# Will this change to a Trainium2 kernel pass its check?

The kernel runs 3 model parts in a row (stable3, qwenmoe, mobilellm) on the 8 cores of one Trainium2 chip. It is written with Tile and Bass and kept as a source tree under src/, which a build step joins into one file. The check builds it, runs it in the instruction-level simulator with the race detector on, and compares the outputs with a reference. The source before the change passes.

## The change

~~~diff
--- a/src/common/stream.py
+++ b/src/common/stream.py
@@ -17,20 +17,10 @@
 def pieces(rows, steps, source):
     for lo, hi in zip(steps, steps[1:]):
         yield hi - lo, rows, lambda ins, lo=lo, hi=hi: source(ins)[:, lo:hi]
-def mix(main, side):
-    main, side = ([(load, i) for load in loads for i in range(len(load.pieces))] for loads in (main, side))
-    placed = 0
-    for k, piece in enumerate(main):
-        while placed * len(main) < len(side) * k:
-            yield side[placed]
-            placed += 1
-        if k == len(main) - 1:
-            yield from side[placed:]
-        yield piece
 class Stream:
-    def __init__(self, cx, order):
+    def __init__(self, cx, loads):
         self.cx, self.tiles = cx, {}
-        self.order = [pair for x in order for pair in ([x] if isinstance(x, tuple) else [(x, i) for i in range(len(x.pieces))])]
+        self.order = [(load, i) for load in loads for i in range(len(load.pieces))]
         self.sems = [cx.tc.alloc_semaphore(f"stream{i}") for i in range(SEMS)]
         self.next, self.live, self.head, self.started = 0, [], 0, []
         self.advance()
--- a/src/mobilellm/plan.py
+++ b/src/mobilellm/plan.py
@@ -91,7 +91,7 @@
 def qkv_loads():
     yield Load("m.k", (KV * E,), _head("w_k"))
     yield Load("m.v", (KV * E,), _head("w_v"))
-    yield Load("m.q", (Q,), _head("w_q", 2))
+    yield Load("m.q", (Q,), _head("w_q", 4))
 def value_loads():
     yield Load("m.vals", (SLOTS * E,), pieces(128, [0, 4, GROUPS], _cache("v")))
 def out_loads():
@@ -100,7 +100,7 @@
         (1, 64, lambda ins: ins["mobilellm_w_o"][512:576, :].unsqueeze(1)),
     ])
 def mlp_loads():
-    yield Load("m.gate", (HID,), pieces(128, [0, 3, 6, J], _rows("w_gate")))
-    yield Load("m.up", (HID,), pieces(128, [0, 3, 6, J], _rows("w_up")))
+    yield Load("m.gate", (HID,), pieces(128, [0, J], _rows("w_gate")))
+    yield Load("m.up", (HID,), pieces(128, [0, 5, J], _rows("w_up")))
     yield Load("m.down", (D,), pieces(128, range(M + 1), lambda ins: ins["mobilellm_w_down"][:, :].rearrange("(c p) d -> p c d", p=128)))
 
--- a/src/qwenmoe/plan.py
+++ b/src/qwenmoe/plan.py
@@ -47,9 +47,8 @@
             def half(ins, h, name=name, e=e):
                 w = ins[f"qwenmoe_w_{name}"][e] if e < ROUTED else ins[f"qwenmoe_w_s{name[0]}"][:, :]
                 return w.rearrange("(h p j) f -> h p j f", h=2, j=HALF)[h]
-            steps = [0, 4, HALF] if e < 2 else [0, HALF]
             yield Load(f"q.{name}{e}", (F,), [
-                piece for h in range(2) for piece in pieces(128, steps, lambda ins, half=half, h=h: half(ins, h))
+                piece for h in range(2) for piece in pieces(128, [0, HALF], lambda ins, half=half, h=h: half(ins, h))
             ])
 def down_loads(part, experts):
     lo, hi = PARTS[part]
--- a/src/schedule.py
+++ b/src/schedule.py
@@ -3,7 +3,7 @@
 from src.common import consts, tables
 from src.common.arena import Arena
 from src.common.exchange import Exchange
-from src.common.stream import Stream, mix
+from src.common.stream import Stream
 from src.common.warm import warm
 from src.mobilellm import attend as m_attend
 from src.mobilellm import config as m_config
@@ -32,16 +32,20 @@
     yield from s_plan.gate_up_loads()
     yield from s_plan.down_loads("a")
     yield from s_plan.down_loads("b")
-    yield from gate_up([0])
-    yield from mix(gate_up([1, 2]), down("a", [0, 1]))
-    yield from mix(gate_up([3]), down("a", [2]))
-    yield from down("a", [3])
+    yield from gate_up([0, 1])
+    yield from down("a", [0])
+    yield from gate_up([2])
+    yield from down("a", [1])
+    yield from gate_up([3])
+    yield from down("a", [2, 3])
     yield from m_plan.key_loads()
     yield from m_plan.qkv_loads()
-    yield from mix([*m_plan.value_loads(), *m_plan.out_loads()], down("b", [0]))
-    *gate_and_up, last = m_plan.mlp_loads()
-    yield from mix([*s_plan.down_loads("c"), *gate_and_up], down("b", [1, 2, 3]))
-    yield last
+    yield from down("b", [0])
+    yield from m_plan.value_loads()
+    yield from m_plan.out_loads()
+    yield from down("b", [1, 2, 3])
+    yield from s_plan.down_loads("c")
+    yield from m_plan.mlp_loads()
 assert {s_config.EPS, q_config.EPS, m_config.EPS} == {consts.EPS}
 def start_stream(cx):
     cx.x1_slots, cx.x1 = {}, {}
@@ -78,12 +82,11 @@
     ("m.values", m_attend.values),
     ("m.oproj", m_oproj.oproj),
     ("x3", m_oproj.share),
+    ("q.downb", partial(q_down.down_b, e=1), partial(q_down.down_b, e=2), q_down.finish_b),
+    ("y1", q_output.send_rest),
     ("s.downc", partial(s_output.send, part="c")),
-    ("q.downb1", partial(q_down.down_b, e=1), partial(q_down.down_b, e=2)),
     ("x3.take", m_oproj.take),
     ("m.mlp", m_mlp.norm, tables.silu),
-    ("q.downb", q_down.finish_b),
-    ("y1", q_output.send_rest),
     ("m.gateup", m_mlp.gateup),
     ("y1.sum", q_output.sum_rest),
     ("m.down", m_mlp.down),
--- a/src/stable3/config.py
+++ b/src/stable3/config.py
@@ -4,7 +4,7 @@
 FULL, REST = divmod(F, 128)
 CHUNKS = FULL + 1
 ROWS = [128] * FULL + [REST]
-LOADS = [[0, 4], [4, 12], [12, 16, 18, 20]]
+LOADS = [[0, 4], [4, 12], [12, 16, 20]]
 PARTS = {"a": (0, 1024), "b": (1024, 2048), "c": (2048, 2560)}
 DOWN_STEPS = [0, 2, 4, 5, 6]
 ALL = ("core_a", "core_b", "hbm")
~~~

## Review

The diff rewrites the constructor of Stream in src/common/stream.py and drops mix. This look opens that file to ask how the load order turns into memory, DMA triggers and semaphores, and what a piece waits for before it is started.

~~~text
$ cat -n src/common/stream.py | sed -n '1,80p'
1	from src.common.arena import RING
2	from src.common.base import BF
3	from src.common.order import after
4	SEMS = 8
5	WINDOW = 2_400_000
6	class Load:
7	    def __init__(self, name, inner, pieces):
8	        self.name, self.inner, self.pieces = name, tuple(inner), list(pieces)
9	    def bytes_of(self, count):
10	        n = 2 * count
11	        for d in self.inner:
12	            n *= d
13	        return -(-n // 32) * 32
14	    @property
15	    def bytes(self):
16	        return sum(self.bytes_of(count) for count, _, _ in self.pieces)
17	def pieces(rows, steps, source):
18	    for lo, hi in zip(steps, steps[1:]):
19	        yield hi - lo, rows, lambda ins, lo=lo, hi=hi: source(ins)[:, lo:hi]
20	def mix(main, side):
21	    main, side = ([(load, i) for load in loads for i in range(len(load.pieces))] for loads in (main, side))
22	    placed = 0
23	    for k, piece in enumerate(main):
24	        while placed * len(main) < len(side) * k:
25	            yield side[placed]
26	            placed += 1
27	        if k == len(main) - 1:
28	            yield from side[placed:]
29	        yield piece
30	class Stream:
31	    def __init__(self, cx, order):
32	        self.cx, self.tiles = cx, {}
33	        self.order = [pair for x in order for pair in ([x] if isinstance(x, tuple) else [(x, i) for i in range(len(x.pieces))])]
34	        self.sems = [cx.tc.alloc_semaphore(f"stream{i}") for i in range(SEMS)]
35	        self.next, self.live, self.head, self.started = 0, [], 0, []
36	        self.advance()
37	    def fits(self, start, size):
38	        return all(start + size <= a or b <= start for a, b, _ in self.live)
39	    def advance(self):
40	        while self.next < len(self.order):
41	            load, i = self.order[self.next]
42	            if i == 0:
43	                start = self.head if self.head + load.bytes <= RING else 0
44	                if not self.fits(start, load.bytes):
45	                    return
46	                self.live.append((start, start + load.bytes, load.name))
47	                self.head, self.tiles[load.name], load.at = start + load.bytes, [], start
48	            self.tiles[load.name].append(self.start(load, i))
49	            self.next += 1
50	    def start(self, load, i):
51	        cx, sem = self.cx, self.sems[len(self.started) % SEMS]
52	        count, parts, source = load.pieces[i]
53	        at, load.at = load.at, load.at + load.bytes_of(count)
54	        tile = cx.arena.ring(f"{load.name}_{i}", (count, *load.inner), BF, at, parts)
55	        with cx.tc.tile_critical(done={(sem, 16): [tile]}, name=f"load {load.name} {i}") as section:
56	            cx.nc.sync.dma_start(out=tile[:], in_=source(cx.ins)).then_inc(sem, 16)
57	        under_way = 0
58	        for earlier, size in reversed(self.started):
59	            if under_way >= WINDOW:
60	                after(cx, section, earlier, "at most WINDOW bytes under way")
61	                break
62	            under_way += size
63	        self.started.append((section, parts * load.bytes_of(count)))
64	        return tile, count
65	    def all(self, *names):
66	        for name in names:
67	            self.check(name)
68	        return [tile for name in names for tile, _ in self.tiles[name]]
69	    def at(self, name, index):
70	        self.check(name)
71	        for tile, count in self.tiles[name]:
72	            if index < count:
73	                return tile[:, index]
74	            index -= count
75	        raise IndexError(name)
76	    def check(self, name):
77	        whole = not any(load.name == name for load, _ in self.order[self.next :])
78	        assert name in self.tiles and whole, f"{name} is not loaded yet; live: {[n for _, _, n in self.live]}"
79	    def retire(self, *names):
80	        for name in names:
~~~

Stream.advance lays pieces in a ring and stops when a load does not fit; start picks semaphore len(started) % 8 and orders a load after one about WINDOW bytes earlier. From the order in the diff, this look at src/schedule.py asks what the order of steps is.

~~~text
$ cat -n src/schedule.py | sed -n '1,80p'
1	from contextlib import ExitStack
2	from functools import partial
3	from src.common import consts, tables
4	from src.common.arena import Arena
5	from src.common.exchange import Exchange
6	from src.common.stream import Stream, mix
7	from src.common.warm import warm
8	from src.mobilellm import attend as m_attend
9	from src.mobilellm import config as m_config
10	from src.mobilellm import mlp as m_mlp
11	from src.mobilellm import oproj as m_oproj
12	from src.mobilellm import output as m_output
13	from src.mobilellm import plan as m_plan
14	from src.mobilellm import prepare as m_prepare
15	from src.mobilellm import qkv as m_qkv
16	from src.qwenmoe import config as q_config
17	from src.qwenmoe import down as q_down
18	from src.qwenmoe import gateup as q_gateup
19	from src.qwenmoe import norm as q_norm
20	from src.qwenmoe import output as q_output
21	from src.qwenmoe import plan as q_plan
22	from src.stable3 import config as s_config
23	from src.stable3 import gateup as s_gateup
24	from src.stable3 import norm as s_norm
25	from src.stable3 import output as s_output
26	from src.stable3 import plan as s_plan
27	class Context:
28	    def __init__(self, tc, ins, outs):
29	        self.tc, self.nc, self.ins, self.outs = tc, tc.nc, ins, outs
30	def loads():
31	    gate_up, down = q_plan.gate_up_loads, q_plan.down_loads
32	    yield from s_plan.gate_up_loads()
33	    yield from s_plan.down_loads("a")
34	    yield from s_plan.down_loads("b")
35	    yield from gate_up([0])
36	    yield from mix(gate_up([1, 2]), down("a", [0, 1]))
37	    yield from mix(gate_up([3]), down("a", [2]))
38	    yield from down("a", [3])
39	    yield from m_plan.key_loads()
40	    yield from m_plan.qkv_loads()
41	    yield from mix([*m_plan.value_loads(), *m_plan.out_loads()], down("b", [0]))
42	    *gate_and_up, last = m_plan.mlp_loads()
43	    yield from mix([*s_plan.down_loads("c"), *gate_and_up], down("b", [1, 2, 3]))
44	    yield last
45	assert {s_config.EPS, q_config.EPS, m_config.EPS} == {consts.EPS}
46	def start_stream(cx):
47	    cx.x1_slots, cx.x1 = {}, {}
48	    cx.stream = Stream(cx, loads())
49	def open_exchange(cx):
50	    cx.exchange = Exchange(cx, cx.stack, ROUTES)
51	ROUTES = [*s_plan.ROUTES, *q_plan.ROUTES, *m_plan.ROUTES]
52	BUFFERS = [*consts.BUFFERS, *s_plan.BUFFERS, *q_plan.BUFFERS, *m_plan.BUFFERS, *(r.buffer() for r in ROUTES)]
53	BANKS = [*consts.BANKS, *s_plan.BANKS, *q_plan.BANKS, *m_plan.BANKS]
54	SCHEDULE = (
55	    ("setup", s_norm.load, tables.log_exp, open_exchange, consts.setup, start_stream, q_norm.load, m_prepare.load),
56	    ("s.norm", partial(warm, count=80), s_norm.norm, tables.silu, consts.identify, s_norm.pick),
57	    ("s.gateup", s_gateup.gateup, tables.log_exp),
58	    ("s.downa", partial(s_output.send, part="a")),
59	    ("s.downb", partial(s_output.send, part="b")),
60	    ("x1a", partial(s_output.share, part="a")),
61	    ("x1b", partial(s_output.share, part="b")),
62	    ("prepare", q_norm.prepare, m_prepare.angles, m_prepare.rope_matrix, m_prepare.picks, consts.spreads, m_output.pick,
63	     s_output.pick_spread, s_output.keep_warm),
64	    ("q.norma", partial(q_norm.norm, part="a"), partial(q_norm.add_squares, part="a"), q_gateup.first_halves),
65	    ("q.norm", partial(q_norm.norm, part="b"), q_gateup.second_half, partial(q_norm.add_squares, part="b")),
66	    ("q.factors", q_norm.factors, tables.silu),
67	    ("q.gateup", q_gateup.pipeline, tables.log_exp),
68	    ("q.downa", q_down.down_a),
69	    ("x2", q_output.share),
70	    ("m.keys", m_prepare.start_keys, m_prepare.keys),
71	    ("x2.take", q_output.take),
72	    ("m.qkv", m_qkv.tokens, m_qkv.project),
73	    ("m.rotate", m_qkv.rotate),
74	    ("m.newvals", m_qkv.new_values),
75	    ("m.scores", m_attend.scores),
76	    ("m.softmax", m_attend.softmax_rows, partial(q_down.down_b, e=0)),
77	    ("m.weights", m_attend.weights),
78	    ("m.values", m_attend.values),
79	    ("m.oproj", m_oproj.oproj),
80	    ("x3", m_oproj.share),
~~~

The lines gave the old loads order and the schedule up to x3; when loads retire was not shown. From Stream.all, at, check and retire in stream.py, this grep asks which functions consume and retire which loads, and what the RING capacity is.

~~~text
$ grep -rnE 'stream\.(all|at|retire|tiles)|retire\(|RING|LOADS|DOWN_STEPS|\.order\b' src
src/qwenmoe/down.py:10:    w, x = cx.stream.at(f"q.down{part}{e}", c)[:rows], cx.q_hid[e][:rows, c]
src/qwenmoe/down.py:23:    pump(cx, f"expert down {part}", groups, [*cx.stream.all(*loads), *(cx.q_hid[e] for e in experts)], **warm)
src/qwenmoe/down.py:24:    cx.stream.retire(*loads)
src/qwenmoe/down.py:45:    cx.stream.retire(f"q.downb{e}")
src/qwenmoe/gateup.py:11:        w = cx.stream.at(_name(t), j)
src/qwenmoe/gateup.py:39:            tiles = cx.stream.all(_name(t))
src/qwenmoe/gateup.py:53:                s.uses(s.pe, [*cx.stream.all(f"q.downa{e}"), cx.q_hid[e]])
src/qwenmoe/gateup.py:57:    cx.stream.retire(*(_name(t) for t in range(2 * EXPERTS)), *(f"q.downa{e}" for e in range(EXPERTS - 1)))
src/stable3/down.py:8:        w = cx.stream.at(name, c)[: ROWS[c], 512 * i : 512 * (i + 1)]
src/stable3/down.py:15:    pump(cx, f"stable3 down {part}", groups, [*cx.stream.all(name), cx.s_hid])
src/stable3/down.py:16:    cx.stream.retire(name)
src/stable3/gateup.py:3:from src.stable3.config import K, LOADS, ROWS
src/stable3/gateup.py:12:        for lo, *_, hi in LOADS:
src/stable3/gateup.py:15:                    w = cx.stream.at(f"s.{name}{lo}", k - lo)
src/stable3/gateup.py:22:                s.uses(s.pe, cx.stream.all(f"s.{name}{lo}"))
src/stable3/gateup.py:28:    cx.stream.retire(*(f"s.{name}{lo}" for lo, *_ in LOADS for name in ("gate", "up")))
src/stable3/config.py:7:LOADS = [[0, 4], [4, 12], [12, 16, 18, 20]]
src/stable3/config.py:9:DOWN_STEPS = [0, 2, 4, 5, 6]
src/stable3/plan.py:5:from src.stable3.config import CHUNKS, D, DOWN_STEPS, F, FULL, K, LOADS, PARTS, REST, T
src/stable3/plan.py:40:    for steps in LOADS:
src/stable3/plan.py:51:    yield Load(f"s.down{part}", (right - left,), [*pieces(128, DOWN_STEPS, full), (1, REST, last)])
src/mobilellm/mlp.py:23:                w, x = cx.stream.at(f"m.{name}", j), cx.m_xg3[j // 5][:, j % 5]
src/mobilellm/mlp.py:31:        s.uses(s.pe, [*cx.stream.all("m.gate", "m.up"), *cx.m_xg3])
src/mobilellm/mlp.py:34:    cx.stream.retire("m.gate", "m.up")
src/mobilellm/mlp.py:39:        return banks[i][:], cx.m_hid[:, m], cx.stream.at("m.down", m)[:, OUT[i]], m == 0, m == M - 1
src/mobilellm/mlp.py:45:    pump(cx, "mlp down", groups, [*cx.stream.all("m.down"), cx.m_hid])
src/mobilellm/mlp.py:46:    cx.stream.retire("m.down")
src/mobilellm/prepare.py:65:                nc.tensor.transpose(out, cx.stream.at("m.keys", 2 * u + half)[:, E * i : E * (i + 1)], cx.eye[:])
src/mobilellm/prepare.py:69:    cx.stream.retire("m.keys")
src/mobilellm/attend.py:36:            w, rows = cx.stream.at("m.vals", q)[:, E * i : E * (i + 2)], slice(12 * q, 12 * q + 12)
src/mobilellm/attend.py:41:    cx.stream.retire("m.vals")
src/mobilellm/qkv.py:13:    return cx.stream.at(f"m.{name}", j)[:, lo:hi]
src/mobilellm/qkv.py:23:    cx.stream.retire("m.q", "m.k", "m.v")
src/mobilellm/oproj.py:9:        (bank[:, j], cx.stream.at("m.wo", c)[:rows, 128 * j : 128 * (j + 1)], cx.m_mix[:rows, c], c == 0 and j == 0, c == 4)
src/mobilellm/oproj.py:13:    cx.stream.retire("m.wo")
src/common/arena.py:2:RING = 132 * 1024
src/common/arena.py:19:        options = [(rest(s, b.bytes, lo, hi), s) for s in starts if RING + s + b.bytes <= TOTAL]
src/common/arena.py:39:        return self.sbuf.tile([b.parts, *b.shape], b.dtype, offset=RING + self.where[name], name=self.tag(name))
src/common/stream.py:1:from src.common.arena import RING
src/common/stream.py:3:from src.common.order import after
(46 lines in all)
~~~

Stream names RING from src/common/arena.py in its import, and calls arena.ring for each piece; how the arena treats overlapping ring tiles was not shown. This look asks how large RING is and how ring tiles are placed.

~~~text
$ cat -n src/common/arena.py | sed -n '1,60p'
1	from src.common.base import P
2	RING = 132 * 1024
3	TOTAL = 206 * 1024
4	BANK = 2048
5	def pack(buffers, stages):
6	    at = {s: i for i, s in enumerate(stages)}
7	    placed, where = [], {}
8	    def rest(start, size, lo, hi):
9	        latest = -1
10	        for off, length, first, last in placed:
11	            if off < start + size and start < off + length:
12	                if first <= hi and lo <= last:
13	                    return None
14	                latest = max(latest, last if last < lo else -1)
15	        return latest
16	    for b in sorted(buffers, key=lambda b: (b.dies != stages[-1], at[b.born], -b.bytes, b.name)):
17	        lo, hi = at[b.born], at[b.dies]
18	        starts = sorted({0, *(off + length for off, length, _, _ in placed)})
19	        options = [(rest(s, b.bytes, lo, hi), s) for s in starts if RING + s + b.bytes <= TOTAL]
20	        options = [o for o in options if o[0] is not None]
21	        assert options, f"SBUF plan: no room for {b.name}"
22	        where[b.name] = min(options)[1]
23	        placed.append((where[b.name], b.bytes, lo, hi))
24	    return where
25	class Arena:
26	    def __init__(self, tc, stack, buffers, banks, stages):
27	        self.sbuf = stack.enter_context(tc.sbuf_pool(name="arena", bufs=1))
28	        self.psum = stack.enter_context(tc.psum_pool(name="banks", bufs=1))
29	        self.buffers = {b.name: b for b in buffers}
30	        self.banks = {b.name: b for b in banks}
31	        assert len(self.buffers) == len(buffers) and len(self.banks) == len(banks)
32	        self.where = pack(buffers, stages)
33	        self.made = 0
34	    def tag(self, name):
35	        self.made += 1
36	        return f"{name}_{self.made}".replace(".", "_")
37	    def sb(self, name):
38	        b = self.buffers[name]
39	        return self.sbuf.tile([b.parts, *b.shape], b.dtype, offset=RING + self.where[name], name=self.tag(name))
40	    def ring(self, name, shape, dtype, offset, parts=P):
41	        return self.sbuf.tile([parts, *shape], dtype, offset=offset, name=self.tag(name))
42	    def ps(self, name):
43	        b = self.banks[name]
44	        return self.psum.tile([b.parts, *b.shape], b.dtype, offset=b.bank * BANK, name=self.tag(name))
~~~

The grep gave retire sites including qwenmoe/down.py:24, 45 and stable3/down.py:16, and arena.py gave RING as 132 KiB and a packer that keys buffers by stage names. The diff drops stage q.downb1 and moves q.downb and y1 ahead of s.downc. Which buffers and banks in src/ name these stages or a neighbouring one as birth or death?

~~~text
$ grep -rnE 'q\.downb|"y1|s\.downc|"x3|"m\.(oproj|mlp|gateup|down|values|softmax|weights|vals)"|Bank\(|Buffer\(' src
src/qwenmoe/down.py:45:    cx.stream.retire(f"q.downb{e}")
src/qwenmoe/output.py:21:    cx.y1_slots = cx.exchange.send("y1.slots", cx.q_part[:].rearrange("p j t -> p (j t)"))
src/qwenmoe/output.py:24:    mine = a.sb("y1.mine")
src/qwenmoe/output.py:25:    fold(cx, a.ps("y1.sum"), [(cx.spread_of[16], cx.y1_slots)], mine, cx.nc.scalar.copy)
src/qwenmoe/output.py:26:    cx.y1 = cx.exchange.send("y1", mine[:])[:].rearrange("p (j t) -> p j t", t=T)
src/qwenmoe/plan.py:16:    *[Buf(f"q.hid{e}", (3, T), BF, "q.norma", "q.downb") for e in range(EXPERTS)],
src/qwenmoe/plan.py:20:    Buf("q.part", (J, T), BF, "q.downa", "y1.sum"),
src/qwenmoe/plan.py:21:    Buf("y1.mine", (J * T // G,), BF, "y1.sum", "y1.rows", 16 * G),
src/qwenmoe/plan.py:22:    Buf("q.y", (D,), BF, "y1.rows", "end", T),
src/qwenmoe/plan.py:26:    Route("y1.slots", "scatter rows", (J * T,)),
src/qwenmoe/plan.py:27:    Route("y1", "gather spread", (J * T,)),
src/qwenmoe/plan.py:30:    Bank("q.gatesB", 6, (ROUTED, T)),
src/qwenmoe/plan.py:31:    *[Bank(f"q.xT{b}", b, (4, T), BF) for b in (4, 5, 6, 7)],
src/qwenmoe/plan.py:32:    Bank("q.stats", 3, (T,)),
src/qwenmoe/plan.py:33:    *[Bank(f"q.gu{b}", b, (3, T)) for b in range(3)],
src/qwenmoe/plan.py:34:    Bank("q.y0", 4, (5, T)),
src/qwenmoe/plan.py:35:    Bank("q.y1", 5, (4, T)),
src/qwenmoe/plan.py:36:    Bank("q.y2", 6, (4, T)),
src/qwenmoe/plan.py:37:    Bank("q.y3", 7, (3, T)),
src/qwenmoe/plan.py:38:    *[Bank(f"x2.rows{b}", b, (3, 128), BF, T) for b in (2, 3, 0)],
src/qwenmoe/plan.py:39:    Bank("x2.sum", 0, (A, 12)),
src/qwenmoe/plan.py:40:    Bank("y1.sum", 6, (J * T // G,), F32, 16 * G),
src/qwenmoe/plan.py:41:    *[Bank(f"q.out{b}", b, (4, 128), BF, T) for b in (6, 7, 3, 0)],
src/stable3/plan.py:18:    Buf("s.hid", (CHUNKS, T), BF, "s.gateup", "s.downc"),
src/stable3/plan.py:29:    Bank("s.tr6", 6, (10, T), BF),
src/stable3/plan.py:30:    Bank("s.tr7", 7, (10, T), BF),
src/stable3/plan.py:31:    Bank("s.gate0", 0, (4, T)),
src/stable3/plan.py:32:    Bank("s.gate1", 1, (3, T)),
src/stable3/plan.py:33:    Bank("s.up0", 2, (4, T)),
src/stable3/plan.py:34:    Bank("s.up1", 3, (3, T)),
src/stable3/plan.py:35:    *[Bank(f"s.y{i}", b, (512,), F32, T) for i, b in enumerate((4, 5, 6, 7, 2))],
src/stable3/plan.py:36:    *[Bank(f"x1.sum{i}", b, (512,), F32, T // 8) for i, b in enumerate((1, 2, 3, 0))],
src/stable3/plan.py:37:    Bank("x1.sum4", 2, (512 // G,), F32, T // 8 * G),
src/mobilellm/mlp.py:39:        return banks[i][:], cx.m_hid[:, m], cx.stream.at("m.down", m)[:, OUT[i]], m == 0, m == M - 1
src/mobilellm/mlp.py:45:    pump(cx, "mlp down", groups, [*cx.stream.all("m.down"), cx.m_hid])
src/mobilellm/mlp.py:46:    cx.stream.retire("m.down")
src/mobilellm/plan.py:10:    Buf("m.g3", (J,), BF, "setup", "m.mlp"),
src/mobilellm/plan.py:15:    Buf("m.eye2", (64,), BF, "prepare", "m.values"),
src/mobilellm/plan.py:16:    Buf("m.pick", (KV, ROWS), BF, "prepare", "m.softmax", 12),
src/mobilellm/plan.py:19:    Buf("m.own", (J, 12), F32, "m.qkv", "m.oproj"),
(110 lines in all)
~~~

The result, cut at 40 of 110 lines, shows that q.hid dies at q.downb and s.hid at s.downc; none of these 40 lines names q.downb1. Retirement of q.downb0 to q.downb3 is part of what frees the ring. This look at src/qwenmoe/down.py asks who retires each and in which banks they accumulate.

~~~text
$ cat -n src/qwenmoe/down.py | sed -n '1,60p'
1	from src.common.lines import pump
2	from src.common.matmul import accumulate
3	from src.qwenmoe.config import A, EXPERTS, NEXT_T, ROWS
4	STEPS = [(e, c) for e in range(EXPERTS) for c in range(3)]
5	PLACES = {"a": [("q.y0", 0, 5), ("q.y1", 5, 4)], "b": [("q.y2", 9, 4), ("q.y3", 13, 3)]}
6	def _matmuls(cx, part, banks, step, i):
7	    e, c = step
8	    _, first, n = PLACES[part][i]
9	    column, rows = (0 if part == "a" else 128 * A), ROWS[c]
10	    w, x = cx.stream.at(f"q.down{part}{e}", c)[:rows], cx.q_hid[e][:rows, c]
11	    return [
12	        (banks[i][:, j - first], w[:, 128 * j - column : 128 * (j + 1) - column], x, step == STEPS[0] and j == first, step == STEPS[-1])
13	        for j in range(first, first + n)
14	    ]
15	def _down(cx, part, banks, steps, copies, **warm):
16	    experts = sorted({e for e, _ in steps})
17	    early = [m for step in steps[:-1] for i in range(2) for m in _matmuls(cx, part, banks, step, i)]
18	    groups = [
19	        ((early if i == 0 else []) + _matmuls(cx, part, banks, steps[-1], i), bank, copies(bank, first, n))
20	        for i, (bank, (_, first, n)) in enumerate(zip(banks, PLACES[part]))
21	    ]
22	    loads = [f"q.down{part}{e}" for e in experts]
23	    pump(cx, f"expert down {part}", groups, [*cx.stream.all(*loads), *(cx.q_hid[e] for e in experts)], **warm)
24	    cx.stream.retire(*loads)
25	def open_a(cx):
26	    cx.q_abanks = [cx.arena.ps(name) for name, _, _ in PLACES["a"]]
27	def block_a(cx, e):
28	    for step in STEPS[3 * e : 3 * e + 3]:
29	        for i in range(2):
30	            for out, w, x, start, stop in _matmuls(cx, "a", cx.q_abanks, step, i):
31	                last = cx.nc.tensor.matmul(out, w, x, start=start, stop=stop, skip_group_check=True)
32	    return last
33	def down_a(cx):
34	    cx.x2_part, cx.q_part = cx.arena.sb("x2.part"), cx.arena.sb("q.part")
35	    view = cx.x2_part[:].rearrange("p j (s h t) -> p h j s t", h=2, t=12)
36	    def copies(bank, first, n):
37	        tokens = bank[:, :, :NEXT_T].rearrange("p j (s t) -> p j s t", s=4)
38	        yield [(cx.x2_part, view[:, h, first : first + n], tokens) for h in range(2)]
39	        yield [(cx.q_part, cx.q_part[:, first : first + n], bank[:])]
40	    _down(cx, "a", cx.q_abanks, STEPS[9:], copies, warm="warm7", every=9)
41	def down_b(cx, e):
42	    if e == 0:
43	        cx.q_banks = [cx.arena.ps(name) for name, _, _ in PLACES["b"]]
44	    accumulate(cx, [m for step in STEPS[3 * e : 3 * e + 3] for i in range(2) for m in _matmuls(cx, "b", cx.q_banks, step, i)])
45	    cx.stream.retire(f"q.downb{e}")
46	def finish_b(cx):
47	    _down(cx, "b", cx.q_banks, STEPS[9:], lambda bank, first, n: [[(cx.q_part, cx.q_part[:, first : first + n], bank[:])]])
~~~

down.py shows down_b accumulating in q.y2 and q.y3 with a retire per expert at line 45, and finish_b draining expert 3 through pump imported from src/common/lines.py; what accumulate waits on was not shown. This look asks how pump orders matmuls, waits and semaphore counts.

~~~text
$ cat -n src/common/lines.py | sed -n '1,70p'
1	class Line:
2	    def __init__(self, sem):
3	        self.sem, self.count = sem, 0
4	    def mark(self, ins):
5	        ins.then_inc(self.sem, 1)
6	        self.count += 1
7	        return self.count
8	    def wait(self, engine, value):
9	        engine.wait_ge(self.sem, value)
10	class Section:
11	    def __init__(self, cx, name, warm=None):
12	        self.cx, self.name, self.done, self.warm = cx, name, {}, warm and cx.arena.ps(warm)
13	        if not hasattr(cx, "line_sems"):
14	            cx.line_sems = {n: cx.tc.alloc_semaphore(f"line_{n}") for n in ("pe", "act", "dve")}
15	    def __enter__(self):
16	        self.pe, self.act, self.dve = (Line(self.cx.line_sems[n]) for n in ("pe", "act", "dve"))
17	        self.guard = self.cx.tc.tile_critical(done=self.done, name=self.name)
18	        self.guard.__enter__()
19	        return self
20	    def uses(self, line, tiles):
21	        self.done.setdefault((line.sem, line.count), []).extend(tiles)
22	    def beat(self, columns=256):
23	        self.cx.nc.tensor.matmul(self.warm[:, :columns], self.cx.eye[:], self.cx.dull[:, :columns], start=True, stop=True)
24	    def __exit__(self, *error):
25	        if self.warm is not None:
26	            self.uses(self.pe, [self.warm, self.cx.eye, self.cx.dull])
27	        return self.guard.__exit__(*error)
28	def pump(cx, name, groups, reads, warm=None, every=0):
29	    nc, count = cx.nc, 0
30	    with Section(cx, name, warm) as s:
31	        for i, (matmuls, bank, copies) in enumerate(groups):
32	            for dst, w, x, start, stop in matmuls:
33	                if every and count % every == 0:
34	                    s.beat()
35	                count += 1
36	                last = nc.tensor.matmul(dst, w, x, start=start, stop=stop, skip_group_check=True)
37	            value = s.pe.mark(last)
38	            on_act = (len(groups) - i) % 2
39	            engine, line = (nc.scalar, s.act) if on_act else (nc.vector, s.dve)
40	            copy = nc.scalar.copy if on_act else nc.vector.tensor_copy
41	            s.pe.wait(engine, value)
42	            for some in copies:
43	                for _, out, view in some:
44	                    ins = copy(out, view)
45	                line.mark(ins)
46	                s.uses(line, [tile for tile, _, _ in some])
47	            s.uses(line, [bank])
48	        s.uses(s.pe, reads)
~~~

lines.py shows that pump starts its counts at zero in each section and releases bank and reads by done entries. Still open: whether the new order of loads wraps the ring of 135168 bytes so that a load is not begun when its reader asserts. From the plan hunks in the diff, which sizes do the Load lines and the config constants give?

~~~text
$ grep -rnE '^(def .*_loads.*|[A-Z][A-Z_]*(, [A-Z_]+)* = [^\[]+.*|PARTS = .*|ROWS = .*|[A-Z]+ = \[.*\]$)|yield Load|(1, [A-Z0-9]+, (lambda|last))' src
src/qwenmoe/down.py:4:STEPS = [(e, c) for e in range(EXPERTS) for c in range(3)]
src/qwenmoe/down.py:5:PLACES = {"a": [("q.y0", 0, 5), ("q.y1", 5, 4)], "b": [("q.y2", 9, 4), ("q.y3", 13, 3)]}
src/qwenmoe/gateup.py:5:SPANS = ((slice(0, 2), ROWS[0]), (slice(2, 3), ROWS[2]))
src/qwenmoe/config.py:1:T, D, EPS = 96, 2048, 1e-06
src/qwenmoe/config.py:2:J = D // 128
src/qwenmoe/config.py:3:HALF = J // 2
src/qwenmoe/config.py:4:ROUTED, F = 3, 704 // 2
src/qwenmoe/config.py:5:EXPERTS = ROUTED + 1
src/qwenmoe/config.py:6:ROWS = [128, 128, 96]
src/qwenmoe/config.py:7:STARTS = [0, 128, 256]
src/qwenmoe/config.py:8:NEXT_T, NEXT = 48, 1152
src/qwenmoe/config.py:9:A = NEXT // 128
src/qwenmoe/config.py:10:ALL, PAIR = ("core_a", "core_b", "hbm"), ("core_a", "core_b")
src/qwenmoe/config.py:11:SPEC = {
src/qwenmoe/plan.py:43:PARTS = {"a": (0, NEXT), "b": (NEXT, D)}
src/qwenmoe/plan.py:44:def gate_up_loads(experts):
src/qwenmoe/plan.py:51:            yield Load(f"q.{name}{e}", (F,), [
src/qwenmoe/plan.py:54:def down_loads(part, experts):
src/qwenmoe/plan.py:60:        yield Load(f"q.down{part}{e}", (hi - lo,), [
src/qwenmoe/plan.py:62:            (1, 96, lambda ins, rows=rows: rows(ins)[STARTS[2] :].unsqueeze(1)),
src/stable3/down.py:3:BANKS = {"a": ("s.y0", "s.y1"), "b": ("s.y2", "s.y3"), "c": ("s.y4",)}
src/stable3/gateup.py:4:SPANS = ((slice(0, 4), 128), (slice(4, 6), 128), (slice(6, 7), ROWS[-1]))
src/stable3/norm.py:5:X_PARTS = {"ab": (0, 2048), "c": (2048, D)}
src/stable3/config.py:1:T, D, EPS = 96, 2560, 1e-06
src/stable3/config.py:2:K = D // 128
src/stable3/config.py:3:F = 6912 // 8
src/stable3/config.py:4:FULL, REST = divmod(F, 128)
src/stable3/config.py:5:CHUNKS = FULL + 1
src/stable3/config.py:6:ROWS = [128] * FULL + [REST]
src/stable3/config.py:7:LOADS = [[0, 4], [4, 12], [12, 16, 18, 20]]
src/stable3/config.py:8:PARTS = {"a": (0, 1024), "b": (1024, 2048), "c": (2048, 2560)}
src/stable3/config.py:10:ALL = ("core_a", "core_b", "hbm")
src/stable3/config.py:11:SPEC = {
src/stable3/output.py:7:SUMS = {"a": ("x1.sum0", "x1.sum1"), "b": ("x1.sum2", "x1.sum3")}
src/stable3/plan.py:39:def gate_up_loads():
src/stable3/plan.py:44:            yield Load(f"s.{name}{steps[0]}", (F,), pieces(128, steps, source))
src/stable3/plan.py:45:def down_loads(part):
src/stable3/plan.py:51:    yield Load(f"s.down{part}", (right - left,), [*pieces(128, DOWN_STEPS, full), (1, REST, last)])
src/mobilellm/config.py:1:T, D, EPS = 48, 1152, 1e-06
src/mobilellm/config.py:2:J = D // 128
(96 lines in all)
~~~

The lines gave 1728 bytes per row of s.gate, 11264 per q.gate or q.up load, 6912 per q.downa and 5376 per q.downb; mobilellm was cut off. From the diff's hunk in src/mobilellm/plan.py, this grep asks what KV, E, Q, HID, SLOTS, GROUPS and M are and how _head, _rows and key_loads cut pieces.

~~~text
$ grep -rnE '^[A-Z][A-Z0-9_]*(, [A-Z0-9_]+)* = |yield Load|yield from|yield [a-z]+|def _(head|rows|cache)|def .*loads|return (lambda|pieces|\[)|_w_o|steps' src/mobilellm
src/mobilellm/config.py:1:T, D, EPS = 48, 1152, 1e-06
src/mobilellm/config.py:2:J = D // 128
src/mobilellm/config.py:3:HEAD = 8
src/mobilellm/config.py:4:B, KV, G, E, S = 12, 3, 3, 64, 192
src/mobilellm/config.py:5:ROWS = B * KV * G
src/mobilellm/config.py:6:GROUPS, SLOTS = 9, 6
src/mobilellm/config.py:7:COUPLES = 20
src/mobilellm/config.py:8:Q = KV * G * E
src/mobilellm/config.py:9:HID = 3072 // 8
src/mobilellm/config.py:10:M = HID // 128
src/mobilellm/config.py:11:SCALE = 0.125
src/mobilellm/config.py:12:OWN = T // 8
src/mobilellm/config.py:13:OUT = [slice(384 * i, 384 * (i + 1)) for i in range(3)]
src/mobilellm/config.py:14:ALL, PAIR = ("core_a", "core_b", "hbm"), ("core_a", "core_b")
src/mobilellm/config.py:15:SPEC = {
src/mobilellm/config.py:21:    "mobilellm_w_o": ("hbm", None),
src/mobilellm/mlp.py:6:SPANS = ((slice(0, M), 128),)
src/mobilellm/plan.py:6:BUFFERS = [
src/mobilellm/plan.py:47:ROUTES = [
src/mobilellm/plan.py:52:BANKS = [
src/mobilellm/plan.py:78:def _head(name, step=HEAD):
src/mobilellm/plan.py:79:    steps = range(0, HEAD + 1, step)
src/mobilellm/plan.py:80:    yield from pieces(128, steps, lambda ins: ins[f"mobilellm_{name}"][:1024].rearrange("(p j) f -> p j f", j=HEAD))
src/mobilellm/plan.py:82:def _rows(name):
src/mobilellm/plan.py:83:    return lambda ins: ins[f"mobilellm_{name}"][:, :].rearrange("(p j) f -> p j f", j=J)
src/mobilellm/plan.py:84:def _cache(name):
src/mobilellm/plan.py:89:def key_loads():
src/mobilellm/plan.py:90:    yield Load("m.keys", (SLOTS * E,), pieces(128, [0, 4, GROUPS], _cache("k")))
src/mobilellm/plan.py:91:def qkv_loads():
src/mobilellm/plan.py:92:    yield Load("m.k", (KV * E,), _head("w_k"))
src/mobilellm/plan.py:93:    yield Load("m.v", (KV * E,), _head("w_v"))
src/mobilellm/plan.py:94:    yield Load("m.q", (Q,), _head("w_q", 2))
src/mobilellm/plan.py:95:def value_loads():
src/mobilellm/plan.py:96:    yield Load("m.vals", (SLOTS * E,), pieces(128, [0, 4, GROUPS], _cache("v")))
src/mobilellm/plan.py:97:def out_loads():
src/mobilellm/plan.py:98:    yield Load("m.wo", (D,), [
src/mobilellm/plan.py:99:        *pieces(128, range(5), lambda ins: ins["mobilellm_w_o"][0:512, :].rearrange("(c p) d -> p c d", p=128)),
src/mobilellm/plan.py:100:        (1, 64, lambda ins: ins["mobilellm_w_o"][512:576, :].unsqueeze(1)),
src/mobilellm/plan.py:102:def mlp_loads():
src/mobilellm/plan.py:103:    yield Load("m.gate", (HID,), pieces(128, [0, 3, 6, J], _rows("w_gate")))
(44 lines in all)
~~~

The sizes (m.keys 6912, m.vals 6912, m.wo 11520, m.gate 6912 bytes) were given; line 81 of plan.py was not shown. In stream.py:51 piece n and piece n-8 share a semaphore, and line 55 lists it with value 16 in done. What do the docs say about tile_critical reusing such a semaphore?

~~~text
$ grep -rnE 'tile_critical|semaphore.*(reuse|clear|reset|share|again)|(reuse|clear|reset|share|again).*semaphore' docs
(library or docs, not printed)
~~~

The search pointed to docs/trainium-docs/programming-models/02-tile.md lines 114 to 175: a value listed in done= is relative to the start of its section, and several sections may list one semaphore; docs engines/05-dma-engines.md:152 warns of two transfers in flight on one semaphore. Does Tile hold a later section until the earlier sharer has finished?

~~~text
$ cat -n docs/trainium-docs/programming-models/02-tile.md | sed -n '136,178p'
(library or docs, not printed)
~~~

The lines said that Tile keeps a running count of a semaphore listed in done=, and that an increment is held until the count of the section before has been reached in full, except for increments from other cores. The diff moves q.downb and y1 between x3 and s.downc. In src/common/exchange.py, named by the Exchange import, how are the routes' semaphores and receive buffers separated?

~~~text
$ cat -n src/common/exchange.py | sed -n '1,80p'
1	from src.common.base import BF, GROUPS, P, Buf
2	from src.common.folds import G
3	from src.common.lines import pump
4	WORDS = {
5	    "scatter rows": dict(rearrange="R (S p) f -> S (R p) f"),
6	    "gather rows": dict(repeat="R p f -> S (R p) f"),
7	    "gather spread": dict(repeat="R (g p) f -> S (R p) (g f)", sizes=dict(g=G)),
8	}
9	class Route:
10	    def __init__(self, name, kind, shape, alone=False, parts=P):
11	        self.name, self.kind, self.shape, self.alone, self.parts = name, kind, shape, alone, parts
12	    def buffer(self):
13	        return Buf(self.name, self.shape, BF, "setup", "end", self.parts)
14	class Exchange:
15	    def __init__(self, cx, stack, routes):
16	        self.cx, self.routes = cx, {r.name: (i, r) for i, r in enumerate(routes)}
17	        self.dests = {r.name: cx.arena.sb(r.name) for r in routes}
18	        self.handle = stack.enter_context(
19	            cx.tc.collective(replica_groups=GROUPS, shared_outs=[d[:] for d in self.dests.values()], sems=len(routes))
20	        )
21	    def send(self, name, source):
22	        i, route = self.routes[name]
23	        dest, sem = self.dests[name], self.handle.sems[i]
24	        n = self.handle.remote_dma_broadcast_einops(dest[:], source, remote_sem=sem, **WORDS[route.kind])
25	        self.handle.wait_inc(sem, n, acquire=[dest[:]], block_collective=route.alone)
26	        self.cx.stream.advance()
27	        return dest
28	def fold_rows(cx, name, slots, mine, banks, spans, first=True):
29	    rows = cx.rows_of[banks[0][:].shape[0]]
30	    groups = [
31	        ([(bank[:], rows[:], slots[:, span], first, True)], bank, [[(mine, mine[:, span], bank[:])]])
32	        for bank, span in zip(banks, spans)
33	    ]
34	    pump(cx, name, groups, [slots, rows])
~~~

exchange.py shows that each route has its own semaphore (line 23) and a buffer kept from setup to end (line 13), so y1 and x3 do not share a count. Still unread: the rest of the mobilellm and common buffers, and gateup.py of qwenmoe. Does the check on the changed kernel confirm that nothing in them fails?

## Verdict

1. The change cuts loads into other pieces, drops mix, reorders loads, and moves finish_b and y1 before s.downc and x3.take.
2. Ring, the weightiest risk: stream.py:42-46 and :78, RING 135168. Bytes: s.gate and s.up 69120 together, s.downa and s.downb 14336 each, so q.gate0 starts at 97792. q.up1 would end at 131584+11264=142848, so it wraps to 0 once the s gates retire. q.up3 would end at 58880+11264=70144 and waits for s.downa (69120-83456). q.downa3, 77056+6912=83968, waits for s.downb (83456-97792). These retire at stable3/down.py:16, before q.norma. m.q waits for q.gate0, retired at qwenmoe/gateup.py:57. Later loads likely fit; m.wo ends near 131968 and q.downb1 wraps to 0.
3. Semaphores: stream.py:51 shares eight. The Tile page says that Tile keeps a running count of a semaphore listed in done= and holds an increment, unless it comes from another core, until the count of the section before has been reached in full, so regrouping likely opens no race.
4. Exchange: exchange.py:13 and :23 give each route a buffer from setup to end and its own semaphore; y1 cannot satisfy x3.
5. Lifetimes: q.hid dies at q.downb (qwenmoe/plan.py:16); s.hid lasts to s.downc (stable3/plan.py:18). q.y2 and q.y3 use banks 6 and 7, s.y4 bank 2.
6. Open: buffers and banks cut from the listing, and SBUF packing room. They are likely harmless, so the kernel passes.

Forecast: passes.

## The check

~~~text
tile_stack_stable3_qwenmoe_mobilellm.py: 39 modules, 1365 lines
Relative error of output 0 in the simulator: 3.004e-03
Relative error of output 1 in the simulator: 4.557e-03
Relative error of output 2 in the simulator: 5.948e-03
1 passed
~~~

## What the pass rests on

The run passed, so the buffers and banks left unread cause no failure that the check sees. From stream.py:42-46, the fits test at line 44 keeps a load such as q.up1 off bytes of s loads that later readers still need. What do the docs say of a pool tile placed at an explicit offset over a tile that is read later?

~~~text
$ grep -rnE 'offset=|overlap.*(tile|release)|releas(e|ed).*(last|later|tile|slot)|deadlocked waiting' docs/trainium-docs/programming-models/02-tile.md
(library or docs, not printed)
~~~

The Tile page says that the first write to a pool tile placed with offset= is held until tiles written earlier on the same bytes have been used for the last time; what dropping fits would do is not shown. A try on the order in loads() is stronger: q.downa2 precedes m.keys. In src/qwenmoe/gateup.py, where lines 53 and 57 name q.downa, which call needs q.downa2 before q.gate0 retires?

~~~text
$ cat -n src/qwenmoe/gateup.py | sed -n '1,58p'
1	from src.common import glu
2	from src.common.lines import Section
3	from src.qwenmoe.config import EXPERTS, HALF, J, ROUTED, ROWS, STARTS
4	from src.qwenmoe.down import block_a, open_a
5	SPANS = ((slice(0, 2), ROWS[0]), (slice(2, 3), ROWS[2]))
6	def _name(t):
7	    return f"q.{'up' if t % 2 else 'gate'}{t // 2}"
8	def _product(cx, t, bank, part):
9	    first = HALF * "ab".index(part)
10	    for j in range(first, first + HALF):
11	        w = cx.stream.at(_name(t), j)
12	        for c, rows in enumerate(ROWS):
13	            last = cx.nc.tensor.matmul(
14	                bank[:rows, c], w[:, STARTS[c] : STARTS[c] + rows], cx.q_xg[part][:, j - first],
15	                start=j == 0 and c == 0, stop=j == J - 1, skip_group_check=True,
16	            )
17	    return last
18	def first_halves(cx):
19	    a = cx.arena
20	    cx.q_hid, cx.q_gu = [a.sb(f"q.hid{e}") for e in range(EXPERTS)], [a.ps(f"q.gu{b}") for b in range(3)]
21	    for t in range(3):
22	        _product(cx, t, cx.q_gu[t], "a")
23	def second_half(cx):
24	    _product(cx, 0, cx.q_gu[0], "b")
25	def pipeline(cx):
26	    nc, a = cx.nc, cx.arena
27	    open_a(cx)
28	    banks, tmps = cx.q_gu, [a.sb("q.tmp0"), a.sb("q.tmp1")]
29	    made, read = {0: None}, {}
30	    def view(t):
31	        return lambda span, rows: banks[t % 3][:rows, span]
32	    with Section(cx, "experts") as s:
33	        def product(t):
34	            if t - 3 in read:
35	                s.dve.wait(nc.tensor, read[t - 3])
36	            for part in "ab" if t > 2 else "b":
37	                last = _product(cx, t, banks[t % 3], part)
38	            made[t] = s.pe.mark(last)
39	            tiles = cx.stream.all(_name(t))
40	            s.uses(s.pe, tiles if t > 2 else tiles[len(tiles) // 2 :])
41	        product(1)
42	        for e in range(EXPERTS):
43	            tmp = tmps[e % 2]
44	            read[2 * e] = glu.shape(cx, s, SPANS, view(2 * e), tmp, cx.q_r[:, ROUTED], made[2 * e])
45	            if e + 1 < EXPERTS:
46	                product(2 * e + 2)
47	            read[2 * e + 1] = glu.finish(cx, s, SPANS, view(2 * e + 1), tmp, cx.q_r[:, e], cx.q_hid[e], made[2 * e + 1])
48	            s.uses(s.dve, [cx.q_hid[e]])
49	            if e + 1 < EXPERTS:
50	                product(2 * e + 3)
51	                s.dve.wait(nc.tensor, read[2 * e + 1])
52	                s.pe.mark(block_a(cx, e))
53	                s.uses(s.pe, [*cx.stream.all(f"q.downa{e}"), cx.q_hid[e]])
54	        s.uses(s.pe, [*banks, *cx.q_xg.values(), *cx.q_abanks])
55	        s.uses(s.act, tmps)
56	        s.uses(s.dve, [*banks, *tmps, cx.q_r])
57	    cx.stream.retire(*(_name(t) for t in range(2 * EXPERTS)), *(f"q.downa{e}" for e in range(EXPERTS - 1)))
~~~

gateup.py answered: with e = 2, block_a at line 52 reads q.downa2, while q.gate0 retires at line 57. Tried here: q.downa2 and q.downa3 after qkv_loads, with the sizes and the fits test unchanged. Does the kernel still build when a load that the pipeline needs would itself lie across bytes that the pipeline has not yet retired?

The place of q.downa2 before m.keys in loads() of src/schedule.py lets it start before the pipeline. Behind m.q it would lie at 94336-101248 if m.k has nine rows, or 92416-99328 if eight. Both cross 97792, where q.gate0 begins, so stream.py:44-45 would return. q.gate0 retires at src/qwenmoe/gateup.py:57, after block_a at line 52 has asked for q.downa2 through Stream.at. Stream.check should then raise its AssertionError, so the build should refuse the kernel.

~~~diff
--- a/src/schedule.py
+++ b/src/schedule.py
@@ -37,9 +37,9 @@
     yield from gate_up([2])
     yield from down("a", [1])
     yield from gate_up([3])
-    yield from down("a", [2, 3])
     yield from m_plan.key_loads()
     yield from m_plan.qkv_loads()
+    yield from down("a", [2, 3])
     yield from down("b", [0])
     yield from m_plan.value_loads()
     yield from m_plan.out_loads()
~~~

The build should stop before any simulation with AssertionError from Stream.check, "q.downa2 is not loaded yet", reached from block_a in pipeline; q.gate0 and m.q should be among the live loads it lists.

~~~text
tile_stack_stable3_qwenmoe_mobilellm.py: 39 modules, 1365 lines
src/main.py:8: in tile_stack_stable3_qwenmoe_mobilellm_kernel
src/schedule.py:106: in schedule__run
src/qwenmoe/gateup.py:52: in qwenmoe_gateup__pipeline
src/qwenmoe/down.py:30: in qwenmoe_down__block_a
src/qwenmoe/down.py:10: in qwenmoe_down___matmuls
src/common/stream.py:60: in at
src/common/stream.py:68: in check
E   AssertionError: q.downa2 is not loaded yet; live: ['q.gate0', 'q.up0', 'q.gate1', 'q.up1', 'q.downa0', 'q.gate2', 'q.up2', 'q.downa1', 'q.gate3', 'q.up3', 'm.keys', 'm.k', 'm.v', 'm.q']
1 failed
~~~

## Why

In loads() of src/schedule.py the changed order keeps q.downa2 ahead of m.keys, m.k, m.v and m.q, and that version passed. Stream.advance in src/common/stream.py returns at the first load whose bytes overlap a live load. In pipeline of src/qwenmoe/gateup.py, block_a reads q.downa2 at line 52, before line 57 retires q.gate0. With q.downa2 and q.downa3 moved behind m.q, the computed place of q.downa2 crossed 97792, where q.gate0 begins, and the build stopped with "q.downa2 is not loaded yet", with q.gate0 and m.q both live. The runs do not isolate the regrouped pieces, the stream semaphores or the moved q.downb and y1 stages. To carry away: the kernel built with q.downa2 ahead of m.keys to m.q, and failed with q.downa2 and q.downa3 behind them.

Read before the verdict: src/common/stream.py:1-80, src/schedule.py:1-80, src/common/arena.py:1-60, src/qwenmoe/down.py:1-60, src/common/lines.py:1-70, docs/trainium-docs/programming-models/02-tile.md:136-178, src/common/exchange.py:1-80.
